# Will this change to a Trainium2 kernel pass its check?

The kernel runs 3 model parts in a row (gte, moonl, ernie) on the 8 cores of one Trainium2 chip. It is written with Tile and Bass and kept as a source tree under src/, which a build step joins into one file. The check builds it, runs it in the instruction-level simulator with the race detector on, and compares the outputs with a reference. The source before the change passes.

## The change

~~~diff
--- a/src/common/exchange.py
+++ b/src/common/exchange.py
@@ -2,7 +2,8 @@
 ARMS = 128
 SENT = 16
 FIRST_BITS = {1: 16, 2: 16, 3: 16, 4: 8, 5: 8, 6: 8, 7: 8}
-FIRST_GOT = sum(FIRST_BITS.values())
+FIRST_GOT_BY_DIE = [sum(n for r, n in FIRST_BITS.items() if r // 4 == d) for d in range(2)]
+FIRST_GOT = sum(FIRST_GOT_BY_DIE)
 GOT = 16
 def to_all(k, dst, src, arrived, sent, kind, pattern, **sizes):
     k.nc.gpsimd.remote_dma_broadcast_einops(dst, src, remote_sem=arrived, local_sem=sent, sizes=sizes or None, **{kind: pattern})
@@ -25,13 +26,16 @@
     first = PhysicalAddress.from_phys(logical_to_physical_core_id(arm.logical - arm.logical % 8))
     return first, get_dma_mask_from_physical(arm.pa.phys, first.phys)
 def to_first(k, slots, src, arrived):
+    pair = arrived if isinstance(arrived, tuple) else (arrived,)
+    gains = FIRST_GOT_BY_DIE if len(pair) > 1 else [FIRST_GOT]
     for arm in k.nc.gpsimd.switch_core_id(n=ARMS):
         r = arm.logical % 8
         if r:
             first, mask = route_to_first(arm)
             assert mask.bit_count() == FIRST_BITS[r], (arm.logical, mask)
-            k.nc.gpsimd.remote_dma(slots[r], src, remote_sem=arrived, local_sem=k.s.sent, pid=first.pnc, routing_id=first.rid, dma_engine_mask=mask)
-            k.nc.gpsimd.sem_inc(arrived, FIRST_GOT)
+            k.nc.gpsimd.remote_dma(slots[r], src, remote_sem=pair[r // 4 % len(pair)], local_sem=k.s.sent, pid=first.pnc, routing_id=first.rid, dma_engine_mask=mask)
+            for sem, n in zip(pair, gains):
+                k.nc.gpsimd.sem_inc(sem, n)
         if r == 0 or FIRST_BITS[r] < SENT:
             k.nc.gpsimd.sem_inc(k.s.sent, SENT - FIRST_BITS.get(r, 0))
 
--- a/src/common/fill.py
+++ b/src/common/fill.py
@@ -9,6 +9,8 @@
     def __call__(self, n):
         for _ in range(n):
             self.taken += next(self.steps, self) is not self
+    def beat(self, i, every):
+        self(i % every == every - 1)
     def to(self, n):
         self(n - self.taken)
     def rest(self):
--- a/src/common/sems.py
+++ b/src/common/sems.py
@@ -8,11 +8,11 @@
     "mtd", "op", "gt", "up", "ga", "hd", "dn", "pt", "su",
     "ro", "mt8", "mtp", "mtc", "lt", "la", "lx", "lz", "ltt", "rk", "rq", "qx", "lp", "kn", "ke", "qo_d", "qo_a", "ko", "rx", "y1", "y3",
     "fh", "fg", "fa", "fd", "fp", "fs", "mz",
-    "kp", "kev_a", "kev_d", "eq", "er", "erp", "es", "em", "emp", "ew", "ev", "en", "eo", "er2", "er3", "ex", "eg", "eh", "ed", "ef", "ey",
+    "kp", "kev_a", "kev_d", "ep", "er", "em", "ew", "en", "er3", "ex", "eh", "ed", "ef", "ey",
     "rwp", "rw", "rwa",
-    "hi", "xa", "xx1", "xp1_1", "xp1_2", "xp1_3", "l0", "xk", "xl", "xn", "xr", "xm", "xx2", "xp2_1", "xp2_2", "xp2_3", "l1", "xf1", "xp3_1", "xp3_2", "xp3_3", "xo", "xh", "x2A", "xf", "sent",
+    "hi", "xa", "xx1", "xp1_1", "xp1_2", "xp1_3", "l0", "xk", "xl", "xn", "xr", "xm", "xx2", "xp2_1", "xp2_2", "xp2_3", "l1", "l1b", "xf1", "xp3_1", "xp3_2", "xp3_3", "xo", "xh", "x2A", "xf", "sent",
     "s_mix", "s_x1", "s_part", "s_lat", "s_mmix", "s_h2", "s_mpart", "s_f1", "s_f2",
-    "done0", "done1", "done2",
+    "done0", "done1", "done1b", "done2",
 )
 def make(tc):
     s = SimpleNamespace(**{n: tc.alloc_semaphore(n) for n in NAMES})
--- a/src/ernie/attn.py
+++ b/src/ernie/attn.py
@@ -1,6 +1,6 @@
 from src.common.isa import ACT, ALU, AX, spread
 from src.common.stream import landed
-from src.ernie.config import COLS, NK, SCALE, SEQ, SPLIT
+from src.ernie.config import COLS, LESS, MAXIMA, MIXED, NEW_LESS, NK, SCALE, SCORES, SEQ, SPLIT, SUMS
 PARTS = ((6, 0, SPLIT), (7, SPLIT, NK - SPLIT))
 def bank(k, part):
     b, _, n = PARTS[part]
@@ -17,44 +17,46 @@
         pe.matmul(new[:, 8 * j : 8 * j + 8], e.eq6[:, 8, j : j + 1].to_broadcast([128, 128]), q, start=j == 0, stop=j == SEQ - 1)
     for part, (_, first, n) in enumerate(PARTS):
         for t in range(n):
+            k.fill(1)
             for j in range(SEQ):
                 last = pe.matmul(bank(k, part)[:, t, 8 * j : 8 * j + 8], e.kT[:, 11 * j + first + t, :], e.eq6[:, 0:8, j], start=t == 0 and j == 0, stop=t == n - 1 and j == SEQ - 1)
-        last.then_inc(s.es, 1)
+        last.then_inc(s.ep, 1)
     k.fill(6)
     pe.wait_ge(s.em, 4)
-    pe.transpose(k.bank.f32(4, 128, rows=(0, COLS)), e.m1[:], k.c.id_f[:]).then_inc(s.emp, 1)
+    pe.transpose(k.bank.f32(4, 128, rows=(0, COLS)), e.m1[:], k.c.id_f[:]).then_inc(s.ep, 1)
     k.fill(4)
     pe.wait_ge(s.em, 6)
     for part, (_, _, n) in enumerate(PARTS):
-        pe.matmul(bank(k, part), k.c.ones[:COLS, :], spread(e.dg[:], 1, n), start=False, stop=True, skip_group_check=True).then_inc(s.emp, 1)
-    pe.matmul(new, k.c.ones[:COLS, :], e.dg[:], start=False, stop=True, skip_group_check=True).then_inc(s.emp, 1)
+        pe.matmul(bank(k, part), k.c.ones[:COLS, :], spread(e.dg[:], 1, n), start=False, stop=True, skip_group_check=True).then_inc(s.ep, 1)
+    pe.matmul(new, k.c.ones[:COLS, :], e.dg[:], start=False, stop=True, skip_group_check=True).then_inc(s.ep, 1)
     k.fill(5)
     pe.wait_ge(s.ew, 2)
     for t in range(NK):
         last = pe.matmul(k.bank.f32(4, COLS), k.c.ones[:], e.pT[:, t, :], start=t == 0, stop=t == NK - 1)
-    last.then_inc(s.ev, 1)
+    last.then_inc(s.ep, 1)
     for j in range(SEQ):
+        k.fill(1)
         for t in range(NK):
             last = pe.matmul(k.bank.f32(6, COLS)[:, 8 * j : 8 * j + 8], e.vc[:, j, t, :], e.pT[:, t, 8 * j : 8 * j + 8], start=t == 0, stop=t == NK - 1)
-    last.then_inc(s.ev, 1)
-    k.fill(3)
+    last.then_inc(s.ep, 1)
+    k.fill.to(96)
 def act(k):
     act, e, s = k.nc.scalar, k.e, k.s
     for part, (_, first, n) in enumerate(PARTS):
-        act.wait_ge(s.emp, 2 + part)
+        act.wait_ge(s.ep, LESS[part])
         act.activation(e.pT[:, first : first + n, :], bank(k, part), ACT.Exp, scale=SCALE).then_inc(s.ew, 1)
-    act.wait_ge(s.emp, 4)
+    act.wait_ge(s.ep, NEW_LESS)
     act.activation(e.pn[:], k.bank.f32(5, COLS), ACT.Exp, scale=SCALE).then_inc(s.ew, 1)
 def dve(k):
     dve, e, s = k.nc.vector, k.e, k.s
     for part, dst in enumerate((e.m1, e.m2)):
-        dve.wait_ge(s.es, part + 1)
+        dve.wait_ge(s.ep, SCORES[part])
         dve.tensor_reduce(dst[:], bank(k, part).rearrange("p t c -> p c t"), axis=AX.X, op=ALU.max).then_inc(s.em, 1)
     dve.wait_ge(s.em, 1)
     dve.tensor_tensor(e.m1[:], e.m1[:], k.bank.f32(5, COLS), op=ALU.max).then_inc(s.em, 1)
     dve.wait_ge(s.em, 3)
     dve.tensor_tensor(e.m1[:], e.m1[:], e.m2[:], op=ALU.max).then_inc(s.em, 1)
-    dve.wait_ge(s.emp, 1)
+    dve.wait_ge(s.ep, MAXIMA)
     dve.tensor_reduce(e.m3[:], k.bank.f32(4, 128, rows=(0, COLS)), axis=AX.X, op=ALU.max).then_inc(s.em, 1)
     dve.wait_ge(s.em, 5)
     dve.tensor_scalar(e.dg[:], k.c.id[:COLS, :COLS], e.m3[:], -1.0, op0=ALU.mult, op1=ALU.mult).then_inc(s.em, 1)
@@ -63,11 +65,11 @@
     groups = lambda ap: ap.rearrange("p (j g) -> p j g", g=8)
     dve.wait_ge(s.ew, 3)
     dve.tensor_tensor(groups(e.pvn[:]), groups(e.pn[:]), spread(e.qk[:, 9, :], 2, 8), op=ALU.mult).then_inc(s.en, 1)
-    dve.wait_ge(s.ev, 1)
+    dve.wait_ge(s.ep, SUMS)
     dve.tensor_tensor(e.tot[:], k.bank.f32(4, COLS), e.pn[:], op=ALU.add).then_inc(s.en, 1)
     dve.wait_ge(s.en, 2)
     dve.reciprocal(e.tot[:], e.tot[:]).then_inc(s.en, 1)
-    dve.wait_ge(s.ev, 2)
+    dve.wait_ge(s.ep, MIXED)
     dve.tensor_tensor(e.pvn[:], k.bank.f32(6, COLS), e.pvn[:], op=ALU.add).then_inc(s.en, 1)
     dve.wait_ge(s.en, 4)
     dve.tensor_tensor(e.emix[:], e.pvn[:], e.tot[:], op=ALU.mult).then_inc(s.en, 1)
--- a/src/ernie/config.py
+++ b/src/ernie/config.py
@@ -4,4 +4,5 @@
 SPLIT = 6
 FT = 3
 SCALE = 0.088388348
+PROJ, SWAP, SCORES, MAXIMA, LESS, NEW_LESS, SUMS, MIXED, OUT, ROWS, TURNED, GATE, UP, DOWN, TOTAL = 1, 2, (3, 4), 5, (6, 7), 8, 9, 10, 11, 12, 13, 14, 15, 16, 17
 
--- a/src/ernie/mlp.py
+++ b/src/ernie/mlp.py
@@ -2,7 +2,7 @@
 from src.common.exchange import FIRST_GOT
 from src.common.isa import ACT, ALU
 from src.common.stream import landed
-from src.ernie.config import FT
+from src.ernie.config import DOWN, FT, GATE, TOTAL, UP
 def pe(k):
     pe, e, s = k.nc.tensor, k.e, k.s
     for name in ("ewg", "ewu", "ewd"):
@@ -13,25 +13,25 @@
         for f in range(FT):
             for t in range(8):
                 last = pe.matmul(out[:, f], w[:, t, f * 128 : f * 128 + 128], e.h2A[:, t, :], start=t == 0, stop=t == 7)
-        last.then_inc(s.eg, 1)
+        last.then_inc(s.ep, 1)
     pe.wait_ge(s.eh, 2)
     y = k.bank.f32(7, 192).rearrange("p (t n) -> p t n", t=8)
     for m in range(8):
         for f in range(FT):
             last = pe.matmul(y[:, m, :], e.ewd[:, f, m * 128 : m * 128 + 128], e.ehid[:, f, :], start=f == 0, stop=f == FT - 1)
-    last.then_inc(s.ed, 1)
+    last.then_inc(s.ep, 1)
 def act(k):
     act, e, s = k.nc.scalar, k.e, k.s
-    act.wait_ge(s.eg, 1)
+    act.wait_ge(s.ep, GATE)
     act.activation(e.eact[:], k.bank.f32(4, 72), ACT.Silu).then_inc(s.eh, 1)
-    act.wait_ge(s.ed, 1)
+    act.wait_ge(s.ep, DOWN)
     act.copy(e.epart[:], k.bank.f32(7, 192)).then_inc(s.ed, 1)
 def dve(k):
     dve, e, s = k.nc.vector, k.e, k.s
-    dve.wait_ge(s.eg, 2)
+    dve.wait_ge(s.ep, UP)
     dve.wait_ge(s.eh, 1)
     dve.tensor_tensor(e.ehid[:].rearrange("p f n -> p (f n)"), e.eact[:], k.bank.f32(5, 72), op=ALU.mult).then_inc(s.eh, 1)
-    dve.wait_ge(s.ed, 2)
+    dve.wait_ge(s.ed, 1)
     dve.tensor_copy(e.parts[:, 0, :], e.epart[:]).then_inc(s.ef, 1)
 def clear(k):
     k.nc.gpsimd.wait_ge(k.s.ko, 2)
@@ -42,7 +42,7 @@
     k.nc.gpsimd.wait_ge(k.s.ones, 7)
 def pool(k):
     e, s = k.e, k.s
-    k.nc.gpsimd.wait_ge(s.ed, 2)
+    k.nc.gpsimd.wait_ge(s.ed, 1)
     exchange.to_first(k, [e.parts[:, r, :] for r in range(8)], e.epart[:], s.xf)
 def finish_pe(k):
     pe, e, s = k.nc.tensor, k.e, k.s
@@ -50,8 +50,8 @@
     pe.wait_ge(s.xf, FIRST_GOT)
     for r in range(8):
         last = pe.matmul(k.bank.f32(6, 192), k.c.id[:], e.parts[:, r, :], start=r == 0, stop=r == 7)
-    last.then_inc(s.ey, 1)
-    pe.wait_ge(s.ey, 2)
+    last.then_inc(s.ep, 1)
+    pe.wait_ge(s.ey, 1)
     for half in range(2):
         for t in range(4):
             last = pe.transpose(k.bank.bf(4 + half, 512, rows=(0, 24))[:, t * 128 : t * 128 + 128], e.yT[:, 4 * half + t, :], k.c.id[:])
@@ -59,7 +59,7 @@
 def finish_dve(k):
     dve, e, s = k.nc.vector, k.e, k.s
     dve.wait_ge(s.x2A, FIRST_GOT)
-    dve.wait_ge(s.ey, 1)
+    dve.wait_ge(s.ep, TOTAL)
     out = e.yT[:].rearrange("p t (i r) -> p t r i", i=3)
     dve.tensor_tensor(out, k.bank.f32(6, 192).rearrange("p (t r i) -> p t r i", t=8, r=8), e.x2A[:].rearrange("p r (t i) -> p t r i", t=8), op=ALU.add).then_inc(s.ey, 1)
     dve.wait_ge(s.rwp, 4)
--- a/src/ernie/oproj.py
+++ b/src/ernie/oproj.py
@@ -4,6 +4,7 @@
 from src.common.isa import ACT, ALU, cast, spread
 from src.common.norms import act_rstd
 from src.common.stream import landed
+from src.ernie.config import OUT, ROWS, TURNED
 def out(k):
     return k.bank.f32(7, 48).rearrange("p (t n) -> p t n", t=8)
 def pe(k):
@@ -13,22 +14,22 @@
     for m in range(8):
         for g in range(8):
             last = pe.matmul(out(k)[:, m, :], e.ewo[:, g, m * 128 : m * 128 + 128], e.emix[:, g::8], start=g == 0, stop=g == 7)
-    last.then_inc(s.eo, 1)
-    k.fill(18)
+    last.then_inc(s.ep, 1)
+    k.fill(48)
     pe.wait_ge(s.nq, 6)
     for t in range(8):
         last = pe.matmul(k.bank.f32(5, 3), k.c.ones[:], e.esq2[:, t, :], start=t == 0, stop=t == 7)
     last.then_inc(s.ns, 1)
-    k.fill(6)
+    k.fill(24)
     pe.wait_ge(s.no, 7)
     for t in range(8):
         last = pe.transpose(k.bank.bf(4, 1024, rows=(0, 3))[:, t * 128 : t * 128 + 128], e.eh2[:, t, :], k.c.id[:])
-    last.then_inc(s.er2, 1)
-    k.fill.to(192)
+    last.then_inc(s.ep, 1)
+    k.fill.rest()
     pe.wait_ge(s.xh, GOT)
     for t in range(8):
         last = pe.transpose(k.bank.bf(6, 192)[:, 24 * t : 24 * t + 24], e.h2R[:, t * 128 : t * 128 + 128], k.c.id[:24, :24])
-    last.then_inc(s.er2, 1)
+    last.then_inc(s.ep, 1)
 def act(k):
     act, e, s = k.nc.scalar, k.e, k.s
     act.wait_ge(s.ex, 3)
@@ -37,7 +38,7 @@
     act_rstd(k, k.bank.f32(5, 3), 1024, k.c.eps[:, 1:2], 5, e.ers2[:])
 def dve(k):
     dve, e, s = k.nc.vector, k.e, k.s
-    dve.wait_ge(s.eo, 1)
+    dve.wait_ge(s.ep, OUT)
     dve.tensor_copy(e.xoS[:], out(k)[:, :, 3:6]).then_inc(s.ex, 1)
     dve.tensor_tensor(e.ex2[:], out(k)[:, :, 0:3], e.x6[:, 0], op=ALU.add).then_inc(s.ex, 1)
     dve.wait_ge(s.ex, 2)
@@ -51,11 +52,11 @@
     dve.tensor_tensor(e.eh2[:], e.exg2[:], spread(e.ers2[:], 1, 8), op=ALU.mult).then_inc(s.no, 1)
 def dve_rows(k):
     dve, e, s = k.nc.vector, k.e, k.s
-    dve.wait_ge(s.er2, 1)
+    dve.wait_ge(s.ep, ROWS)
     dve.tensor_copy(e.hrow[:], k.bank.bf(4, 1024, rows=(0, 3))).then_inc(s.er3, 1)
 def dve_all(k):
     dve, e, s = k.nc.vector, k.e, k.s
-    dve.wait_ge(s.er2, 2)
+    dve.wait_ge(s.ep, TURNED)
     dve.tensor_copy(e.h2A[:].rearrange("p t n -> p (t n)"), k.bank.bf(6, 192)).then_inc(s.er3, 1)
 def pool(k):
     pool, e, s = k.nc.gpsimd, k.e, k.s
--- a/src/ernie/qkv.py
+++ b/src/ernie/qkv.py
@@ -2,6 +2,7 @@
 from src.common.isa import ACT, ALU, cast, spread
 from src.common.norms import act_rstd
 from src.common.stream import landed
+from src.ernie.config import PROJ, SWAP
 def act(k):
     act, e, s = k.nc.scalar, k.e, k.s
     act.wait_ge(s.y3, 1)
@@ -23,10 +24,11 @@
         w, first = ((e.ewq, 128 * j), (e.ewk, 0), (e.ewv, 0))[max(0, j - 7)]
         for t in range(8):
             last = pe.matmul(ps[:, j], w[:, t, first : first + 128], e.eh6[:, :, t, :], start=t == 0, stop=t == 7)
-    last.then_inc(s.eq, 1)
+            k.fill.beat(t, 5)
+    last.then_inc(s.ep, 1)
     k.fill(3)
     pe.wait_ge(s.er, 1)
-    pe.matmul(k.bank.f32(5, 54), k.c.swap_f[:], e.qk[:, 0:9].rearrange("p j n -> p (j n)"), start=True, stop=True).then_inc(s.erp, 1)
+    pe.matmul(k.bank.f32(5, 54), k.c.swap_f[:], e.qk[:, 0:9].rearrange("p j n -> p (j n)"), start=True, stop=True).then_inc(s.ep, 1)
     k.fill(2)
 def dve(k):
     dve, e, s = k.nc.vector, k.e, k.s
@@ -35,11 +37,11 @@
     dve.wait_ge(s.ng, 5)
     dve.wait_ge(s.nr, 5)
     dve.tensor_tensor(e.eh6[:], e.exg[:], spread(e.ers[:].rearrange("p (s n) -> p s n", s=2), 2, 8), op=ALU.mult).then_inc(s.no, 1)
-    dve.wait_ge(s.eq, 1)
+    dve.wait_ge(s.ep, PROJ)
     dve.tensor_copy(e.qk[:].rearrange("p j n -> p (j n)"), k.bank.f32(4, 60)).then_inc(s.er, 1)
     dve.wait_ge(s.er, 1)
     dve.tensor_scalar(e.et[:], e.qk[:, 0:9], k.c.ecs[:, 0:1], None, op0=ALU.mult).then_inc(s.er, 1)
     dve.wait_ge(s.er, 2)
-    dve.wait_ge(s.erp, 1)
+    dve.wait_ge(s.ep, SWAP)
     dve.scalar_tensor_tensor(e.eq6[:].rearrange("p j n -> p (j n)"), k.bank.f32(5, 54), k.c.ecs[:, 1:2], e.et[:].rearrange("p j n -> p (j n)"), op0=ALU.mult, op1=ALU.add).then_inc(s.er, 1)
 
--- a/src/moonl/first.py
+++ b/src/moonl/first.py
@@ -45,6 +45,7 @@
     for f in range(len(HIDDEN)):
         for i in range(8):
             last = pe.matmul(out[:, i], m.mwd[:, f, i * 128 : i * 128 + 128], m.fhid[:, f, :], start=f == 0 and i == 0, stop=f == len(HIDDEN) - 1 and i == 7)
+        k.fill(1)
     last.then_inc(s.fd, 1)
     k.fill(24)
 def act(k):
--- a/src/moonl/plan.py
+++ b/src/moonl/plan.py
@@ -1,6 +1,6 @@
 from src.common.arena import ACTS, ACTS_END, END, KB, LAND, LAND_END, W1, W2, W3, stack
 from src.common.isa import BF, F32, P
-KEEP = stack(LAND + 16 * KB, LAND_END, ("land1", (64, 8, 1024), BF), ("latA", (P, 8, 2, 64), BF), ("krA", (96, 8, 64), BF), ("qA", (96, 8, 128), BF))
+KEEP = stack(LAND + 16 * KB, LAND_END, ("land1", (64, 4, 1024), BF), ("land1b", (64, 4, 1024), BF), ("latA", (P, 8, 2, 64), BF), ("krA", (96, 8, 64), BF), ("qA", (96, 8, 128), BF))
 MLP = {**stack(W1, W2, ("mwd", (P, 6, 1024), BF)), **stack(W2, W3, ("mwg", (P, 8, 704), BF), ("mwu", (P, 8, 704), BF))}
 OUT = stack(W3 + 34 * KB, END, ("mwo", (P, 8, 1024), BF))
 IN = stack(W3, W3 + 34 * KB, ("wq9", (P, 9, 12, 128), BF), ("wkv", (P, 8, 288), BF), ("lift", (P, 2, 2, 128), BF), ("tab", (64, 2, 16), BF), ("tab8", (64, 2, 8, 16), BF))
--- a/src/moonl/rows.py
+++ b/src/moonl/rows.py
@@ -1,4 +1,7 @@
 from src.common import exchange
+from src.common.exchange import FIRST_GOT_BY_DIE
+def landing(k, r):
+    return (k.m.land1, k.m.land1b)[r // 4][:, r % 4, :]
 def half(k, x):
     return k.bank.bf(2 + x, 512, rows=(0, 64))
 def pe(k):
@@ -19,9 +22,15 @@
     dve, m, s = k.nc.vector, k.m, k.s
     dve.wait_ge(s.rw, 3)
     dve.wait_ge(s.rwa, 1)
-    dve.tensor_copy(m.land1[:, 0, :], m.mrows[:]).then_inc(s.rw, 1)
+    dve.tensor_copy(landing(k, 0), m.mrows[:]).then_inc(s.rw, 1)
 def pool(k):
     k.nc.gpsimd.wait_ge(k.s.rw, 3)
     k.nc.gpsimd.wait_ge(k.s.rwa, 1)
-    exchange.to_first(k, [k.m.land1[:, r, :] for r in range(8)], k.m.mrows[:], k.s.l1)
+    exchange.to_first(k, [landing(k, r) for r in range(8)], k.m.mrows[:], (k.s.l1, k.s.l1b))
+def pool_done(k):
+    pool, s = k.nc.gpsimd, k.s
+    pool.wait_ge(s.rw, 4)
+    for arrived, n, done in ((s.l1, FIRST_GOT_BY_DIE[0], s.done1), (s.l1b, FIRST_GOT_BY_DIE[1], s.done1b)):
+        pool.wait_ge(arrived, n)
+        pool.sem_inc(done, 1)
 
--- a/src/schedule.py
+++ b/src/schedule.py
@@ -38,9 +38,8 @@
     items += [gate(s.s_lat, 4 * SENT), gate(s.mz, 1)] + m_loads.down_w(k) + e_loads.key_value_w(k)
     items += [gate(s.kev_a, 8), gate(s.kev_d, 9)] + e_loads.queries(k)
     items += [gate(s.s_mmix, SENT)] + values
-    out = e_loads.out_w(k)
-    items += [gate(s.s_f1, 3 * SENT), gate(s.s_h2, 3 * SENT)] + out[:2]
-    items += [gate(s.s_f2, 4 * SENT)] + out[2:] + e_loads.gate_w(k) + e_loads.down_w(k) + e_loads.up_w(k)
+    items += [gate(s.s_f2, 4 * SENT)] + e_loads.out_w(k)
+    items += e_loads.gate_w(k) + e_loads.up_w(k) + e_loads.down_w(k)
     return items
 def sp(k):
     nc, s = k.nc, k.s
@@ -78,13 +77,10 @@
     m_oproj.pool(k)
     m_first.pool(k)
     e_oproj.pool(k)
-    m_mlp.pool(k, (0, 1))
+    m_mlp.pool(k, (0, 1, 2))
     e_mlp.pool(k)
-    m_mlp.pool(k, (2,))
     m_rows.pool(k)
-    nc.gpsimd.wait_ge(s.rw, 4)
-    nc.gpsimd.wait_ge(s.l1, FIRST_GOT)
-    nc.gpsimd.sem_inc(s.done1, 1)
+    m_rows.pool_done(k)
     for sem, sends in ((s.s_mpart, 3), (s.s_f1, 3), (s.s_f2, 4), (s.sent, 7)):
         nc.gpsimd.wait_ge(sem, sends * SENT)
 def pe(k):
@@ -117,7 +113,6 @@
     e_attn.pe(k)
     e_oproj.pe(k)
     e_mlp.pe(k)
-    k.fill.rest()
     m_rows.pe(k)
     e_mlp.finish_pe(k)
 def act(k):
@@ -139,12 +134,10 @@
     e_qkv.act(k)
     m_mlp.act_up(k, (0,))
     e_attn.act(k)
-    m_mlp.act_up(k, (1,))
+    m_mlp.act_up(k, (1, 2))
     e_oproj.act(k)
-    m_mlp.act_up(k, (2,), back=False)
-    m_mlp.act_parts(k, (0, 1))
+    m_mlp.act_parts(k, (0, 1, 2))
     e_mlp.act(k)
-    m_mlp.act_parts(k, (2,))
     m_rows.act(k)
     e_mlp.finish_act(k)
 def dve(k):
@@ -167,10 +160,9 @@
     e_attn.dve(k)
     m_mlp.dve_up(k, (0,))
     e_attn.dve_mix(k)
+    m_mlp.dve_up(k, (1, 2))
     e_oproj.dve(k)
-    m_mlp.dve_up(k, (1,))
     e_oproj.dve_rows(k)
-    m_mlp.dve_up(k, (2,))
     e_oproj.dve_all(k)
     e_mlp.dve(k)
     m_mlp.dve_sum(k, (0, 1, 2))
@@ -185,15 +177,18 @@
     s = k.s
     k.ga, k.ma = g_attn.describe(k), m_attn.describe(k)
     placed = [t[:] for part in (k.c, k.g, k.m, k.e) for t in vars(part).values()] + [k.bank.all[:]]
-    rows = {s.done0: k.g.land0[:], s.done1: k.m.land1[:]}
+    rows = {s.done0: k.g.land0[:], s.done1: k.m.land1[:], s.done1b: k.m.land1b[:]}
     done = {(sem, 1): [t] for sem, t in rows.items()} | {(s.done2, 2): [t for t in placed if all(t.tensor.name != r.tensor.name for r in rows.values())]}
     with tc.tile_critical(name="layers", done=done):
         for program in (sp, pool, pe, act, dve):
             program(k)
     out = outs[0][:, :].rearrange("(j r) d -> j r d", r=8)
+    out1 = outs[1][:, :].rearrange("(i r) d -> i r d", r=8)
     with tc.If(k.pid == 0):
-        nc.sync.dma_start(out[16:80], k.g.land0[0:64])
-        nc.sync.dma_start(out[0:16], k.g.land0[64:80])
-        nc.sync.dma_start(outs[1][:, :].rearrange("(i r) d -> i r d", r=8), k.m.land1[:])
+        for r in range(8):
+            nc.sync.dma_start(out[16:80, r], k.g.land0[0:64, r])
+            nc.sync.dma_start(out[0:16, r], k.g.land0[64:80, r])
+        for r in range(8):
+            nc.sync.dma_start(out1[:, r], m_rows.landing(k, r))
     nc.scalar.dma_start(outs[2][:, :], k.e.erows[:])
 
~~~

## Review

The diff merges several ernie semaphores into ep, splits the moonl landing, reorders engine programs and moves filler steps. What order do loads, sp and the start of pool in src/schedule.py have?

~~~text
$ cat -n src/schedule.py | sed -n '1,80p'
1	from types import SimpleNamespace
2	from src.common import arena, attention, consts, params, sems, stream
3	from src.common import exchange, fill, warm
4	from src.common.exchange import FIRST_GOT, SENT
5	from src.ernie import attn as e_attn
6	from src.ernie import keys as e_keys
7	from src.ernie import loads as e_loads
8	from src.ernie import mlp as e_mlp
9	from src.ernie import oproj as e_oproj
10	from src.ernie import plan as e_plan
11	from src.ernie import qkv as e_qkv
12	from src.gte import attn as g_attn
13	from src.gte import loads as g_loads
14	from src.gte import mlp as g_mlp
15	from src.gte import oproj as g_oproj
16	from src.gte import plan as g_plan
17	from src.gte import qkv as g_qkv
18	from src.gte import rows as g_rows
19	from src.gte import turn as g_turn
20	from src.moonl import attn as m_attn
21	from src.moonl import first as m_first
22	from src.moonl import inp as m_inp
23	from src.moonl import lift as m_lift
24	from src.moonl import loads as m_loads
25	from src.moonl import mlp as m_mlp
26	from src.moonl import oproj as m_oproj
27	from src.moonl import plan as m_plan
28	from src.moonl import proj as m_proj
29	from src.moonl import reorder as m_reorder
30	from src.moonl import rows as m_rows
31	def loads(k):
32	    s, gate = k.s, stream.gate
33	    values = e_loads.values(k)
34	    items = g_loads.own(k) + g_loads.up_w(k) + g_loads.down_w(k) + m_loads.queries(k)
35	    items += [gate(s.s_mix, 2 * SENT)] + m_loads.latent(k)
36	    items += [gate(s.s_x1, 3 * SENT)] + m_loads.out_w(k) + m_loads.gate_up_w(k)
37	    items += [gate(s.s_part, 3 * SENT), gate(s.dn, 4)] + e_loads.keys(k)
38	    items += [gate(s.s_lat, 4 * SENT), gate(s.mz, 1)] + m_loads.down_w(k) + e_loads.key_value_w(k)
39	    items += [gate(s.kev_a, 8), gate(s.kev_d, 9)] + e_loads.queries(k)
40	    items += [gate(s.s_mmix, SENT)] + values
41	    out = e_loads.out_w(k)
42	    items += [gate(s.s_f1, 3 * SENT), gate(s.s_h2, 3 * SENT)] + out[:2]
43	    items += [gate(s.s_f2, 4 * SENT)] + out[2:] + e_loads.gate_w(k) + e_loads.down_w(k) + e_loads.up_w(k)
44	    return items
45	def sp(k):
46	    nc, s = k.nc, k.s
47	    first = g_loads.inputs(k) + g_loads.out_w(k) + g_loads.gate_w(k)
48	    stream.issue(k, first, window=sems.RING)
49	    k.pid = nc.sync.partition_id()
50	    rest = loads(k)
51	    k.at = stream.places(first + rest)
52	    stream.issue(k, rest, len(first))
53	    nc.sync.wait_ge(s.rw, 2)
54	    nc.sync.wait_ge(s.l0, FIRST_GOT)
55	    nc.sync.nop().then_inc(s.done0, 1)
56	def pool(k):
57	    nc, s = k.nc, k.s
58	    consts.pool(k)
59	    g_qkv.pool_fill(k)
60	    g_qkv.pool(k, k.g.wkh, k.g.wk, "wk")
61	    g_turn.pool(k)
62	    g_qkv.pool(k, k.g.wqh, k.g.wq, "wq")
63	    exchange.hello(k)
64	    consts.pool_loads(k)
65	    attention.pool(k, k.ga)
66	    g_attn.pool(k)
67	    g_oproj.pool(k)
68	    m_reorder.pool(k)
69	    m_first.pool_clear(k)
70	    g_mlp.pool(k)
71	    m_inp.pool(k)
72	    m_proj.pool(k)
73	    m_lift.pool(k)
74	    g_rows.pool(k)
75	    attention.pool(k, k.ma)
76	    e_mlp.clear(k)
77	    m_attn.pool(k)
78	    m_oproj.pool(k)
79	    m_first.pool(k)
80	    e_oproj.pool(k)
~~~

Lines 1-80 of src/schedule.py were shown. What follows for pe, act and dve?

~~~text
$ cat -n src/schedule.py | sed -n '80,159p'
80	    e_oproj.pool(k)
81	    m_mlp.pool(k, (0, 1))
82	    e_mlp.pool(k)
83	    m_mlp.pool(k, (2,))
84	    m_rows.pool(k)
85	    nc.gpsimd.wait_ge(s.rw, 4)
86	    nc.gpsimd.wait_ge(s.l1, FIRST_GOT)
87	    nc.gpsimd.sem_inc(s.done1, 1)
88	    for sem, sends in ((s.s_mpart, 3), (s.s_f1, 3), (s.s_f2, 4), (s.sent, 7)):
89	        nc.gpsimd.wait_ge(sem, sends * SENT)
90	def pe(k):
91	    k.pid_pe = k.nc.tensor.partition_id()
92	    k.nc.tensor.wait_ge(k.s.ones, 1)
93	    warm.keep(k, 6, 7)
94	    g_turn.pe(k, (0, 1, 2))
95	    g_turn.pe_biases(k)
96	    g_qkv.pe(k, 0)
97	    g_turn.pe(k, (3, 4))
98	    g_turn.pe_tables(k)
99	    g_qkv.pe(k, 1)
100	    g_qkv.pe(k, 2)
101	    g_qkv.pe_values(k)
102	    g_attn.pe(k, k.ga)
103	    g_turn.pe_own(k)
104	    params.pe(k)
105	    g_oproj.pe(k)
106	    g_mlp.pe(k)
107	    m_inp.pe(k)
108	    m_proj.pe(k)
109	    g_rows.pe(k)
110	    e_keys.pe(k)
111	    m_lift.pe(k)
112	    m_attn.pe(k, k.ma)
113	    m_oproj.pe(k)
114	    k.fill.give(m_mlp.steps(k))
115	    m_first.pe(k)
116	    e_qkv.pe(k)
117	    e_attn.pe(k)
118	    e_oproj.pe(k)
119	    e_mlp.pe(k)
120	    k.fill.rest()
121	    m_rows.pe(k)
122	    e_mlp.finish_pe(k)
123	def act(k):
124	    consts.act_loads(k)
125	    k.nc.scalar.preload_act_table_set("natural_log_exp_and_others")
126	    g_turn.act(k)
127	    g_qkv.act(k)
128	    attention.act(k, k.ga)
129	    g_turn.act_own(k)
130	    g_oproj.act(k)
131	    g_mlp.act(k)
132	    m_inp.act(k)
133	    m_proj.act(k)
134	    e_keys.act(k)
135	    m_lift.act(k)
136	    attention.act(k, k.ma)
137	    m_oproj.act(k)
138	    m_first.act(k)
139	    e_qkv.act(k)
140	    m_mlp.act_up(k, (0,))
141	    e_attn.act(k)
142	    m_mlp.act_up(k, (1,))
143	    e_oproj.act(k)
144	    m_mlp.act_up(k, (2,), back=False)
145	    m_mlp.act_parts(k, (0, 1))
146	    e_mlp.act(k)
147	    m_mlp.act_parts(k, (2,))
148	    m_rows.act(k)
149	    e_mlp.finish_act(k)
150	def dve(k):
151	    k.pid_dve = k.nc.vector.partition_id()
152	    g_turn.dve(k)
153	    g_qkv.dve(k)
154	    attention.dve(k, k.ga)
155	    params.dve(k)
156	    g_oproj.dve(k)
157	    g_mlp.dve(k)
158	    m_inp.dve(k)
159	    m_proj.dve(k)
~~~

The lines showed pe, act and part of dve. In the change, m_mlp.act_up for group 2 moves ahead of e_oproj.act on the scalar engine, where group 1 already stood. Which order has dve after line 159, and how are done and outputs formed?

~~~text
$ cat -n src/schedule.py | sed -n '159,202p'
159	    m_proj.dve(k)
160	    g_rows.dve(k)
161	    e_keys.dve(k)
162	    m_lift.dve(k)
163	    attention.dve(k, k.ma)
164	    m_oproj.dve(k)
165	    m_first.dve(k)
166	    e_qkv.dve(k)
167	    e_attn.dve(k)
168	    m_mlp.dve_up(k, (0,))
169	    e_attn.dve_mix(k)
170	    e_oproj.dve(k)
171	    m_mlp.dve_up(k, (1,))
172	    e_oproj.dve_rows(k)
173	    m_mlp.dve_up(k, (2,))
174	    e_oproj.dve_all(k)
175	    e_mlp.dve(k)
176	    m_mlp.dve_sum(k, (0, 1, 2))
177	    m_mlp.dve_last(k)
178	    m_rows.dve(k)
179	    m_rows.dve_land(k)
180	    e_mlp.finish_dve(k)
181	def run(tc, ins, outs):
182	    nc = tc.nc
183	    k = SimpleNamespace(tc=tc, nc=nc, ins=ins, outs=outs, s=sems.make(tc), bank=arena.Banks(nc), tables=consts.tables(nc), fill=fill.Fill())
184	    k.c, k.g, k.m, k.e = (arena.place(nc, p) for p in (consts.PLAN, g_plan.PLAN, m_plan.PLAN, e_plan.PLAN))
185	    s = k.s
186	    k.ga, k.ma = g_attn.describe(k), m_attn.describe(k)
187	    placed = [t[:] for part in (k.c, k.g, k.m, k.e) for t in vars(part).values()] + [k.bank.all[:]]
188	    rows = {s.done0: k.g.land0[:], s.done1: k.m.land1[:]}
189	    done = {(sem, 1): [t] for sem, t in rows.items()} | {(s.done2, 2): [t for t in placed if all(t.tensor.name != r.tensor.name for r in rows.values())]}
190	    with tc.tile_critical(name="layers", done=done):
191	        for program in (sp, pool, pe, act, dve):
192	            program(k)
193	    out = outs[0][:, :].rearrange("(j r) d -> j r d", r=8)
194	    with tc.If(k.pid == 0):
195	        nc.sync.dma_start(out[16:80], k.g.land0[0:64])
196	        nc.sync.dma_start(out[0:16], k.g.land0[64:80])
197	        nc.sync.dma_start(outs[1][:, :].rearrange("(i r) d -> i r d", r=8), k.m.land1[:])
198	    nc.scalar.dma_start(outs[2][:, :], k.e.erows[:])
~~~

The pe, act, pool and dve orders in src/schedule.py are known. How does m_mlp.steps of src/moonl/mlp.py yield its filler matmuls, and which semaphores does it wait on?

~~~text
$ cat -n src/moonl/mlp.py | sed -n '1,80p'
1	from src.common import exchange, mlp, norms
2	from src.common.exchange import GOT
3	from src.common.isa import ALU
4	from src.moonl.config import CFG
5	G0, D0, P0 = 6, 4, 3
6	def steps(k):
7	    pe, m, s = k.nc.tensor, k.m, k.s
8	    pe.wait_ge(s.no, 5)
9	    pe.wait_ge(s.xx2, 3 * GOT)
10	    for g in range(len(CFG.GROUPS)):
11	        yield from mlp.up_steps(k, CFG, m.h2[:], m.mwg, m.mwu, g, G0)
12	    yield from mlp.down_steps(k, CFG, m.mhid, m.mwd, G0)
13	def act_up(k, groups, back=True):
14	    k.nc.scalar.preload_act_table(CFG.FUNC)
15	    for g in groups:
16	        mlp.up_act(k, CFG, k.m.mact, g, G0)
17	    if back:
18	        k.nc.scalar.preload_act_table_set(norms.TABLES)
19	def act_parts(k, runs):
20	    for j in runs:
21	        mlp.part_act(k, CFG, k.m.mpart, j, D0)
22	def dve_up(k, groups):
23	    for g in groups:
24	        mlp.up_dve(k, CFG, k.m.mact, k.m.mhid, g, G0)
25	def dve_sum(k, runs):
26	    m, s = k.m, k.s
27	    mlp.sum_dve(k, CFG, m.x2[:].rearrange("p t n -> p (t n)"), m.mrecv, m.mu[:], (s.xp2_1, s.xp2_2, s.xp2_3), 3, runs)
28	def dve_last(k):
29	    dve, m, s = k.nc.vector, k.m, k.s
30	    dve.wait_ge(s.su, 6)
31	    dve.wait_ge(s.dn, D0 + 4)
32	    dve.tensor_tensor(m.y1T[:].rearrange("p t n -> p (t n)"), mlp.out(k, CFG, 0), m.mu[:], op=ALU.add).then_inc(s.y1, 1)
33	def pool(k, runs):
34	    m, s = k.m, k.s
35	    for j in runs:
36	        x = CFG.ORDER[j]
37	        k.nc.gpsimd.wait_ge(s.pt, P0 + j + 1)
38	        exchange.to_die(k, [(x, m.mrecv[:, x - 1], m.mpart[:, x - 1], (s.xp2_1, s.xp2_2, s.xp2_3)[x - 1])], s.s_mpart)
~~~

src/moonl/mlp.py was shown: steps waits no and xx2, then up and down steps, and G0, D0, P0 are 6, 4, 3. Which banks, semaphores and yield points do up_steps, down_steps, up_act, up_dve and part_act have?

~~~text
$ cat -n src/common/mlp.py | sed -n '1,80p'
1	from src.common.isa import ALU
2	SLOTS = 4
3	def bank(k, cfg, b, j):
4	    n = SLOTS * cfg.TOK
5	    return k.bank.f32(b, n, at=j * n)
6	def whole(k, cfg, b, g):
7	    return k.bank.f32(b, len(cfg.GROUPS[g]) * SLOTS * cfg.TOK)
8	def out(k, cfg, slot):
9	    return k.bank.f32(cfg.DOWN + slot, cfg.KT * cfg.TOK)
10	def up_steps(k, cfg, xp, wg, wu, g, g0):
11	    pe, s = k.nc.tensor, k.s
12	    if g >= 2:
13	        pe.wait_ge(s.hd, g0 + g - 1)
14	    for w, b, sem in ((wg, g % 2, s.gt), (wu, 2 + g % 2, s.up)):
15	        for j, f in enumerate(cfg.GROUPS[g]):
16	            first = cfg.TILES[f]
17	            dst = bank(k, cfg, b, j).rearrange("p (s n) -> p s n", s=SLOTS)
18	            for t in range(cfg.KT):
19	                last = pe.matmul(dst, w[:, t, first : first + 128], xp[:, :, t, :], start=t == 0, stop=t == cfg.KT - 1)
20	                if t == cfg.KT - 1 and f == cfg.GROUPS[g][-1]:
21	                    last.then_inc(sem, 1)
22	                yield
23	def up_act(k, cfg, buf, g, g0):
24	    act, s = k.nc.scalar, k.s
25	    src = whole(k, cfg, g % 2, g)
26	    act.wait_ge(s.gt, g0 + g + 1)
27	    if g >= 2:
28	        act.wait_ge(s.hd, g0 + g - 1)
29	    act.activation(buf[:, g % 2, : src.shape[1]], src, cfg.FUNC).then_inc(s.ga, 1)
30	def up_dve(k, cfg, buf, hid, g, g0):
31	    dve, s = k.nc.vector, k.s
32	    src, tiles = whole(k, cfg, 2 + g % 2, g), cfg.GROUPS[g]
33	    dve.wait_ge(s.up, g0 + g + 1)
34	    dve.wait_ge(s.ga, g0 + g + 1)
35	    dst = hid[:, tiles[0] : tiles[-1] + 1, :].rearrange("p m n -> p (m n)")
36	    dve.tensor_tensor(dst, buf[:, g % 2, : src.shape[1]], src, op=ALU.mult).then_inc(s.hd, 1)
37	def down_steps(k, cfg, hid, wd, g0):
38	    pe, s = k.nc.tensor, k.s
39	    for slot in cfg.ORDER:
40	        ps = out(k, cfg, slot)
41	        for g, tiles in enumerate(cfg.GROUPS):
42	            if slot == cfg.ORDER[0]:
43	                pe.wait_ge(s.hd, g0 + (max(g + 1, len(cfg.GROUPS) - 1) if cfg.DOWN < 4 else g + 1))
44	            for f in tiles:
45	                for m in range(cfg.KT):
46	                    last = pe.matmul(ps[:, m * cfg.TOK : (m + 1) * cfg.TOK], wd[:, f, m * 128 : (m + 1) * 128], hid[:, f, slot * cfg.TOK : (slot + 1) * cfg.TOK],
47	                                     start=f == 0 and m == 0, stop=f == len(cfg.TILES) - 1 and m == cfg.KT - 1)
48	                    if f == len(cfg.TILES) - 1 and m == cfg.KT - 1:
49	                        last.then_inc(s.dn, 1)
50	                    yield
51	def part_act(k, cfg, part, j, d0):
52	    act, s = k.nc.scalar, k.s
53	    x = cfg.ORDER[j]
54	    act.wait_ge(s.dn, d0 + j + 1)
55	    act.copy(part[:, x - 1], out(k, cfg, x)).then_inc(s.pt, 1)
56	def sum_dve(k, cfg, x, recv, u, arrived, u0, runs=range(SLOTS - 1)):
57	    dve, s = k.nc.vector, k.s
58	    for j in runs:
59	        slot = cfg.ORDER[j]
60	        dve.wait_ge(arrived[slot - 1], 16)
61	        if j:
62	            dve.wait_ge(s.su, u0 + j)
63	        dve.tensor_tensor(u, u if j else x, recv[:, slot - 1], op=ALU.add).then_inc(s.su, 1)
~~~

The wait positions of up_steps, down_steps, up_act, up_dve and part_act are known. Before the yields are counted, how does Fill in src/common/fill.py count steps taken, and what do to and rest do when the steps are exhausted?

~~~text
$ cat -n src/common/fill.py | sed -n '1,30p'
1	def run(steps):
2	    for _ in steps:
3	        pass
4	class Fill:
5	    def __init__(self):
6	        self.give(iter(()))
7	    def give(self, steps):
8	        self.steps, self.taken = steps, 0
9	    def __call__(self, n):
10	        for _ in range(n):
11	            self.taken += next(self.steps, self) is not self
12	    def to(self, n):
13	        self(n - self.taken)
14	    def rest(self):
15	        run(self.steps)
~~~

What do the ernie attention programs in src/ernie/attn.py do line by line, in particular banks 4 to 7 and the waits before their reuse?

~~~text
$ cat -n src/ernie/attn.py | sed -n '1,76p'
1	from src.common.isa import ACT, ALU, AX, spread
2	from src.common.stream import landed
3	from src.ernie.config import COLS, NK, SCALE, SEQ, SPLIT
4	PARTS = ((6, 0, SPLIT), (7, SPLIT, NK - SPLIT))
5	def bank(k, part):
6	    b, _, n = PARTS[part]
7	    return k.bank.f32(b, COLS * n).rearrange("p (t c) -> p t c", c=COLS)
8	def pe(k):
9	    pe, e, s = k.nc.tensor, k.e, k.s
10	    landed(k, pe, "vc")
11	    pe.wait_ge(s.er, 3)
12	    pe.wait_ge(s.kev_d, 9)
13	    pe.wait_ge(s.kev_a, 8)
14	    new = k.bank.f32(5, COLS)
15	    for j in range(SEQ):
16	        q = e.eq6[:, 0:8, j]
17	        pe.matmul(new[:, 8 * j : 8 * j + 8], e.eq6[:, 8, j : j + 1].to_broadcast([128, 128]), q, start=j == 0, stop=j == SEQ - 1)
18	    for part, (_, first, n) in enumerate(PARTS):
19	        for t in range(n):
20	            for j in range(SEQ):
21	                last = pe.matmul(bank(k, part)[:, t, 8 * j : 8 * j + 8], e.kT[:, 11 * j + first + t, :], e.eq6[:, 0:8, j], start=t == 0 and j == 0, stop=t == n - 1 and j == SEQ - 1)
22	        last.then_inc(s.es, 1)
23	    k.fill(6)
24	    pe.wait_ge(s.em, 4)
25	    pe.transpose(k.bank.f32(4, 128, rows=(0, COLS)), e.m1[:], k.c.id_f[:]).then_inc(s.emp, 1)
26	    k.fill(4)
27	    pe.wait_ge(s.em, 6)
28	    for part, (_, _, n) in enumerate(PARTS):
29	        pe.matmul(bank(k, part), k.c.ones[:COLS, :], spread(e.dg[:], 1, n), start=False, stop=True, skip_group_check=True).then_inc(s.emp, 1)
30	    pe.matmul(new, k.c.ones[:COLS, :], e.dg[:], start=False, stop=True, skip_group_check=True).then_inc(s.emp, 1)
31	    k.fill(5)
32	    pe.wait_ge(s.ew, 2)
33	    for t in range(NK):
34	        last = pe.matmul(k.bank.f32(4, COLS), k.c.ones[:], e.pT[:, t, :], start=t == 0, stop=t == NK - 1)
35	    last.then_inc(s.ev, 1)
36	    for j in range(SEQ):
37	        for t in range(NK):
38	            last = pe.matmul(k.bank.f32(6, COLS)[:, 8 * j : 8 * j + 8], e.vc[:, j, t, :], e.pT[:, t, 8 * j : 8 * j + 8], start=t == 0, stop=t == NK - 1)
39	    last.then_inc(s.ev, 1)
40	    k.fill(3)
41	def act(k):
42	    act, e, s = k.nc.scalar, k.e, k.s
43	    for part, (_, first, n) in enumerate(PARTS):
44	        act.wait_ge(s.emp, 2 + part)
45	        act.activation(e.pT[:, first : first + n, :], bank(k, part), ACT.Exp, scale=SCALE).then_inc(s.ew, 1)
46	    act.wait_ge(s.emp, 4)
47	    act.activation(e.pn[:], k.bank.f32(5, COLS), ACT.Exp, scale=SCALE).then_inc(s.ew, 1)
48	def dve(k):
49	    dve, e, s = k.nc.vector, k.e, k.s
50	    for part, dst in enumerate((e.m1, e.m2)):
51	        dve.wait_ge(s.es, part + 1)
52	        dve.tensor_reduce(dst[:], bank(k, part).rearrange("p t c -> p c t"), axis=AX.X, op=ALU.max).then_inc(s.em, 1)
53	    dve.wait_ge(s.em, 1)
54	    dve.tensor_tensor(e.m1[:], e.m1[:], k.bank.f32(5, COLS), op=ALU.max).then_inc(s.em, 1)
55	    dve.wait_ge(s.em, 3)
56	    dve.tensor_tensor(e.m1[:], e.m1[:], e.m2[:], op=ALU.max).then_inc(s.em, 1)
57	    dve.wait_ge(s.emp, 1)
58	    dve.tensor_reduce(e.m3[:], k.bank.f32(4, 128, rows=(0, COLS)), axis=AX.X, op=ALU.max).then_inc(s.em, 1)
59	    dve.wait_ge(s.em, 5)
60	    dve.tensor_scalar(e.dg[:], k.c.id[:COLS, :COLS], e.m3[:], -1.0, op0=ALU.mult, op1=ALU.mult).then_inc(s.em, 1)
61	def dve_mix(k):
62	    dve, e, s = k.nc.vector, k.e, k.s
63	    groups = lambda ap: ap.rearrange("p (j g) -> p j g", g=8)
64	    dve.wait_ge(s.ew, 3)
65	    dve.tensor_tensor(groups(e.pvn[:]), groups(e.pn[:]), spread(e.qk[:, 9, :], 2, 8), op=ALU.mult).then_inc(s.en, 1)
66	    dve.wait_ge(s.ev, 1)
67	    dve.tensor_tensor(e.tot[:], k.bank.f32(4, COLS), e.pn[:], op=ALU.add).then_inc(s.en, 1)
68	    dve.wait_ge(s.en, 2)
69	    dve.reciprocal(e.tot[:], e.tot[:]).then_inc(s.en, 1)
70	    dve.wait_ge(s.ev, 2)
71	    dve.tensor_tensor(e.pvn[:], k.bank.f32(6, COLS), e.pvn[:], op=ALU.add).then_inc(s.en, 1)
72	    dve.wait_ge(s.en, 4)
73	    dve.tensor_tensor(e.emix[:], e.pvn[:], e.tot[:], op=ALU.mult).then_inc(s.en, 1)
~~~

Which waits and buffers does src/ernie/oproj.py use on each engine, including pool with its exchange?

~~~text
$ cat -n src/ernie/oproj.py | sed -n '1,75p'
1	from src.common import exchange
2	from src.common.consts import col
3	from src.common.exchange import GOT
4	from src.common.isa import ACT, ALU, cast, spread
5	from src.common.norms import act_rstd
6	from src.common.stream import landed
7	def out(k):
8	    return k.bank.f32(7, 48).rearrange("p (t n) -> p t n", t=8)
9	def pe(k):
10	    pe, e, s = k.nc.tensor, k.e, k.s
11	    landed(k, pe, "ewo")
12	    pe.wait_ge(s.en, 5)
13	    for m in range(8):
14	        for g in range(8):
15	            last = pe.matmul(out(k)[:, m, :], e.ewo[:, g, m * 128 : m * 128 + 128], e.emix[:, g::8], start=g == 0, stop=g == 7)
16	    last.then_inc(s.eo, 1)
17	    k.fill(18)
18	    pe.wait_ge(s.nq, 6)
19	    for t in range(8):
20	        last = pe.matmul(k.bank.f32(5, 3), k.c.ones[:], e.esq2[:, t, :], start=t == 0, stop=t == 7)
21	    last.then_inc(s.ns, 1)
22	    k.fill(6)
23	    pe.wait_ge(s.no, 7)
24	    for t in range(8):
25	        last = pe.transpose(k.bank.bf(4, 1024, rows=(0, 3))[:, t * 128 : t * 128 + 128], e.eh2[:, t, :], k.c.id[:])
26	    last.then_inc(s.er2, 1)
27	    k.fill.to(192)
28	    pe.wait_ge(s.xh, GOT)
29	    for t in range(8):
30	        last = pe.transpose(k.bank.bf(6, 192)[:, 24 * t : 24 * t + 24], e.h2R[:, t * 128 : t * 128 + 128], k.c.id[:24, :24])
31	    last.then_inc(s.er2, 1)
32	def act(k):
33	    act, e, s = k.nc.scalar, k.e, k.s
34	    act.wait_ge(s.ex, 3)
35	    act.activation(e.esq2[:], e.ex2[:], ACT.Square).then_inc(s.nq, 1)
36	    act.wait_ge(s.ns, 8)
37	    act_rstd(k, k.bank.f32(5, 3), 1024, k.c.eps[:, 1:2], 5, e.ers2[:])
38	def dve(k):
39	    dve, e, s = k.nc.vector, k.e, k.s
40	    dve.wait_ge(s.eo, 1)
41	    dve.tensor_copy(e.xoS[:], out(k)[:, :, 3:6]).then_inc(s.ex, 1)
42	    dve.tensor_tensor(e.ex2[:], out(k)[:, :, 0:3], e.x6[:, 0], op=ALU.add).then_inc(s.ex, 1)
43	    dve.wait_ge(s.ex, 2)
44	    dve.wait_ge(s.xo, GOT)
45	    dve.tensor_tensor(e.ex2[:], e.ex2[:], e.xoR[:], op=ALU.add).then_inc(s.ex, 1)
46	    dve.wait_ge(s.ex, 3)
47	    dve.tensor_tensor(e.exg2[:], e.ex2[:], cast(col(k, "ernie_g_m"), 3), op=ALU.mult).then_inc(s.ng, 1)
48	    dve.tensor_copy(e.x2A[:, 0, :], e.ex2[:].rearrange("p t n -> p (t n)")).then_inc(s.ef, 1)
49	    dve.wait_ge(s.ng, 6)
50	    dve.wait_ge(s.nr, 6)
51	    dve.tensor_tensor(e.eh2[:], e.exg2[:], spread(e.ers2[:], 1, 8), op=ALU.mult).then_inc(s.no, 1)
52	def dve_rows(k):
53	    dve, e, s = k.nc.vector, k.e, k.s
54	    dve.wait_ge(s.er2, 1)
55	    dve.tensor_copy(e.hrow[:], k.bank.bf(4, 1024, rows=(0, 3))).then_inc(s.er3, 1)
56	def dve_all(k):
57	    dve, e, s = k.nc.vector, k.e, k.s
58	    dve.wait_ge(s.er2, 2)
59	    dve.tensor_copy(e.h2A[:].rearrange("p t n -> p (t n)"), k.bank.bf(6, 192)).then_inc(s.er3, 1)
60	def pool(k):
61	    pool, e, s = k.nc.gpsimd, k.e, k.s
62	    flat = lambda t: t[:].rearrange("p t n -> p (t n)")
63	    pool.wait_ge(s.ex, 1)
64	    exchange.to_partner(k, e.xoR[:], e.xoS[:], s.xo, s.sent)
65	    pool.wait_ge(s.er3, 1)
66	    exchange.to_all(k, e.h2R[:], e.hrow[:], s.xh, s.sent, "repeat", "R i n -> S (R i) n")
67	    exchange.to_first(k, [e.x2A[:, r, :] for r in range(8)], flat(e.ex2), s.x2A)
~~~

Fill counts each yield, and up_steps lines 12-13 wait for hd at g0+g-1 for group 2. Hazards opened: (a) filler reaches group 2 before dve_up(0) on DVE, (b) ep count order, (c) land1 split and to_first pair counts, (d) reordered act, dve, pool. How many fills does qkv pe take?

~~~text
$ cat -n src/ernie/qkv.py | sed -n '1,50p'
1	from src.common.consts import col
2	from src.common.isa import ACT, ALU, cast, spread
3	from src.common.norms import act_rstd
4	from src.common.stream import landed
5	def act(k):
6	    act, e, s = k.nc.scalar, k.e, k.s
7	    act.wait_ge(s.y3, 1)
8	    act.activation(e.esq[:], e.x6[:], ACT.Square).then_inc(s.nq, 1)
9	    act.wait_ge(s.ns, 7)
10	    act_rstd(k, k.bank.f32(7, 6), 1024, k.c.eps[:, 1:2], 4, e.ers[:])
11	def pe(k):
12	    pe, e, s = k.nc.tensor, k.e, k.s
13	    pe.wait_ge(s.nq, 5)
14	    for t in range(8):
15	        last = pe.matmul(k.bank.f32(7, 6).rearrange("p (s n) -> p s n", s=2), k.c.ones[:], e.esq[:, :, t, :], start=t == 0, stop=t == 7)
16	    last.then_inc(s.ns, 1)
17	    k.fill(6)
18	    for name in ("ewk", "ewv", "ewq"):
19	        landed(k, pe, name)
20	    pe.wait_ge(s.no, 6)
21	    ps = k.bank.f32(4, 60).rearrange("p (j s n) -> p j s n", j=10, s=2)
22	    for j in range(10):
23	        w, first = ((e.ewq, 128 * j), (e.ewk, 0), (e.ewv, 0))[max(0, j - 7)]
24	        for t in range(8):
25	            last = pe.matmul(ps[:, j], w[:, t, first : first + 128], e.eh6[:, :, t, :], start=t == 0, stop=t == 7)
26	    last.then_inc(s.eq, 1)
27	    k.fill(3)
28	    pe.wait_ge(s.er, 1)
29	    pe.matmul(k.bank.f32(5, 54), k.c.swap_f[:], e.qk[:, 0:9].rearrange("p j n -> p (j n)"), start=True, stop=True).then_inc(s.erp, 1)
30	    k.fill(2)
31	def dve(k):
32	    dve, e, s = k.nc.vector, k.e, k.s
33	    dve.wait_ge(s.y3, 1)
34	    dve.tensor_tensor(e.exg[:], e.x6[:], spread(cast(col(k, "ernie_g_a"), 3), 1, 2), op=ALU.mult).then_inc(s.ng, 1)
35	    dve.wait_ge(s.ng, 5)
36	    dve.wait_ge(s.nr, 5)
37	    dve.tensor_tensor(e.eh6[:], e.exg[:], spread(e.ers[:].rearrange("p (s n) -> p s n", s=2), 2, 8), op=ALU.mult).then_inc(s.no, 1)
38	    dve.wait_ge(s.eq, 1)
39	    dve.tensor_copy(e.qk[:].rearrange("p j n -> p (j n)"), k.bank.f32(4, 60)).then_inc(s.er, 1)
40	    dve.wait_ge(s.er, 1)
41	    dve.tensor_scalar(e.et[:], e.qk[:, 0:9], k.c.ecs[:, 0:1], None, op0=ALU.mult).then_inc(s.er, 1)
42	    dve.wait_ge(s.er, 2)
43	    dve.wait_ge(s.erp, 1)
44	    dve.scalar_tensor_tensor(e.eq6[:].rearrange("p j n -> p (j n)"), k.bank.f32(5, 54), k.c.ecs[:, 1:2], e.et[:].rearrange("p j n -> p (j n)"), op0=ALU.mult, op1=ALU.add).then_inc(s.er, 1)
~~~

Hazard (a) depends on the taken count. Which HIDDEN loop and fills does m_first.pe in src/moonl/first.py have, and on which waits does it stand?

~~~text
$ cat -n src/moonl/first.py | sed -n '1,75p'
1	from src.common import exchange
2	from src.common.exchange import GOT
3	from src.common.isa import ALU, BF, spread
4	from src.common.norms import TABLES
5	from src.common.stream import landed
6	from src.moonl.config import CFG, FIRST, HIDDEN
7	SLOT = (1, 0, 2, 3)
8	OWN = SLOT.index(0)
9	N = 8 * FIRST
10	COLS = len(SLOT) * FIRST
11	def normed(k):
12	    return k.m.hF[:, :, 0 : N // 2].bitcast(BF).rearrange("p b (t n) -> p b t n", t=8)
13	def residual(k):
14	    return k.m.hF[:, :, N // 2 : N // 2 + N]
15	def down(k):
16	    return k.bank.f32(6, 8 * COLS).rearrange("p (m b n) -> p b m n", m=8, b=len(SLOT))
17	def columns(ap):
18	    return ap.rearrange("p (t n) -> p t n", t=8)
19	def dve_copy(k):
20	    k.nc.vector.tensor_copy(columns(residual(k)[:, OWN]), k.m.x2[:, :, 0:FIRST]).then_inc(k.s.fh, 1)
21	def dve_norm(k):
22	    m, s = k.m, k.s
23	    k.nc.vector.tensor_tensor(normed(k)[:, OWN], m.xg2[:, :, 0:FIRST], spread(m.rs2[:, 0:FIRST], 1, 8), op=ALU.mult).then_inc(s.fh, 1)
24	def pool_send(k):
25	    m, s = k.m, k.s
26	    k.nc.gpsimd.wait_ge(s.fh, 2)
27	    exchange.to_die(k, [(x, m.hF[:, SLOT.index(x)], m.hF[:, OWN], s.xf1) for x in range(1, 4)], s.s_f1)
28	def pool_clear(k):
29	    k.nc.gpsimd.wait_ge(k.s.op, 1)
30	    k.nc.gpsimd.memset(k.m.mwd[:, 5], 0.0).then_inc(k.s.mz, 1)
31	def pe(k):
32	    pe, m, s = k.nc.tensor, k.m, k.s
33	    for name in ("mwg", "mwu", "mwd"):
34	        landed(k, pe, name)
35	    pe.wait_ge(s.fh, 2)
36	    pe.wait_ge(s.xf1, 3 * GOT)
37	    for w, b in ((m.mwg, 4), (m.mwu, 5)):
38	        out = k.bank.f32(b, len(HIDDEN) * COLS).rearrange("p (f b n) -> p f b n", f=len(HIDDEN), b=len(SLOT))
39	        for f, first in enumerate(HIDDEN):
40	            for t in range(8):
41	                last = pe.matmul(out[:, f], w[:, t, first : first + 128], normed(k)[:, :, t, :], start=t == 0, stop=t == 7)
42	        last.then_inc(s.fg, 1)
43	    pe.wait_ge(s.fa, 2)
44	    out = k.bank.f32(6, 8 * COLS).rearrange("p (m c) -> p m c", m=8)
45	    for f in range(len(HIDDEN)):
46	        for i in range(8):
47	            last = pe.matmul(out[:, i], m.mwd[:, f, i * 128 : i * 128 + 128], m.fhid[:, f, :], start=f == 0 and i == 0, stop=f == len(HIDDEN) - 1 and i == 7)
48	    last.then_inc(s.fd, 1)
49	    k.fill(24)
50	def act(k):
51	    act, m, s = k.nc.scalar, k.m, k.s
52	    act.preload_act_table(CFG.FUNC)
53	    act.wait_ge(s.fg, 1)
54	    act.activation(m.fact[:], k.bank.f32(4, len(HIDDEN) * COLS), CFG.FUNC).then_inc(s.fa, 1)
55	    act.preload_act_table_set(TABLES)
56	def dve(k):
57	    dve, m, s = k.nc.vector, k.m, k.s
58	    dve.wait_ge(s.fg, 2)
59	    dve.wait_ge(s.fa, 1)
60	    dve.tensor_tensor(m.fhid[:].rearrange("p f c -> p (f c)"), m.fact[:], k.bank.f32(5, len(HIDDEN) * COLS), op=ALU.mult).then_inc(s.fa, 1)
61	    dve.wait_ge(s.fd, 1)
62	    dve.tensor_copy(m.fpart[:].rearrange("p b (m n) -> p b m n", m=8), down(k)).then_inc(s.fp, 1)
63	    for j, x in enumerate((0, 1)):
64	        b = SLOT.index(x)
65	        dve.tensor_tensor(columns(m.fu[:, j]), columns(residual(k)[:, b]), down(k)[:, b], op=ALU.add).then_inc(s.fs, 1)
66	    flat = lambda ap: ap.rearrange("p j n -> p (j n)")
67	    for x in range(1, 4):
68	        dve.wait_ge(s.fs, x + 1)
69	        dve.wait_ge((s.xp3_1, s.xp3_2, s.xp3_3)[x - 1], 2 * GOT if x == 3 else GOT)
70	        out = k.e.x6[:].rearrange("p j t n -> p (j t n)") if x == 3 else flat(m.fu[:])
71	        dve.tensor_tensor(out, flat(m.fu[:]), flat(m.frecv[:, x - 1]), op=ALU.add).then_inc(s.y3 if x == 3 else s.fs, 1)
72	def pool(k):
73	    m, s = k.m, k.s
74	    k.nc.gpsimd.wait_ge(s.fp, 1)
75	    two, three = SLOT.index(2), SLOT.index(3)
~~~

Hazard (a) depends on constants too. What are NK and SPLIT for ernie and KT, TOK, HIDDEN and GROUPS for moonl in the config files?

~~~text
$ grep -rnE '^(NK|SEQ|SPLIT|COLS|KT|TOK|FT|FIRST|HIDDEN|GROUPS|CFG|.*NK.*=)' src
src/gte/config.py:3:KT = 6
src/gte/config.py:4:TOK = 80
src/gte/config.py:5:HIDDEN = [128 * f for f in range(6)]
src/gte/config.py:6:GROUPS = [(f,) for f in range(6)]
src/gte/config.py:10:CFG = SimpleNamespace(KT=KT, TOK=TOK, TILES=HIDDEN, GROUPS=GROUPS, FUNC=FUNC, DOWN=4, ORDER=(1, 2, 3, 0))
src/gte/qkv.py:4:BANKS = ((4, 5), (6, 7), (0, 1))
src/gte/qkv.py:5:VBANKS = ((2, (0, 1)), (3, (2, 3)), (4, (4,)))
src/ernie/config.py:2:COLS = SEQ * GROUP
src/ernie/config.py:3:NK = 11
src/ernie/config.py:4:SPLIT = 6
src/ernie/config.py:5:FT = 3
src/ernie/keys.py:2:GROUPS = [list(range(g, min(g + 4, 66))) for g in range(0, 66, 4)]
src/moonl/first.py:10:COLS = len(SLOT) * FIRST
src/moonl/config.py:3:KT, TOK = 8, 64
src/moonl/config.py:4:HIDDEN = [128 * f for f in range(5)] + [576]
src/moonl/config.py:5:GROUPS = [(0, 1), (2, 3), (4, 5)]
src/moonl/config.py:6:FIRST = 3
src/moonl/config.py:10:CFG = SimpleNamespace(KT=KT, TOK=TOK, TILES=HIDDEN, GROUPS=GROUPS, FUNC=FUNC, DOWN=0, ORDER=(1, 3, 2, 0))
src/moonl/plan.py:22:FIRST = stack(ATT["mix"][0] + KB, ACTS_END, ("hF", (P, 4, 36), F32), ("frecv", (P, 3, 2, 24), BF), ("fact", (P, 72), F32), ("fhid", (P, 6, 12), BF), ("fpart", (P, 4, 24), BF), ("fu", (P, 2, 24), F32))
src/moonl/plan.py:23:FIRST_END = FIRST["fu"][0] + 192
src/common/arena.py:8:BANK = 512
src/common/exchange.py:4:FIRST_BITS = {1: 16, 2: 16, 3: 16, 4: 8, 5: 8, 6: 8, 7: 8}
src/common/exchange.py:5:FIRST_GOT = sum(FIRST_BITS.values())
~~~

With 32 steps per group, old group 2 begins in oproj's fill(18), at the 65th step. The changed counts give 6+24, 6+10+3+2 and 11 before attn's fill(6), so 62, and the fill takes steps 63 to 68. The wait at step 65 needs hd at 7. How many groups does src/gte/mlp.py pass to up_dve?

~~~text
$ cat -n src/gte/mlp.py | sed -n '8,45p'
8	    return ap.rearrange("p (t n) -> p t n", t=6)
9	def pe(k):
10	    pe, g, s = k.nc.tensor, k.g, k.s
11	    for name in ("gwg", "gwu", "gwd"):
12	        landed(k, pe, name)
13	    pe.wait_ge(s.no, 1)
14	    pe.wait_ge(s.nz, 2)
15	    pe.wait_ge(s.nr, 1)
16	    pe.wait_ge(s.xx1, 3 * GOT)
17	    for j in range(6):
18	        fill.run(mlp.up_steps(k, CFG, g.x1T[:], g.wg, g.wu, j, 0))
19	    fill.run(mlp.down_steps(k, CFG, g.hid, g.wd, 0))
20	    norms.ln_pe(k, 1, 0, g.zb[:], g.sq[:], sums(k, 0), 1)
21	    warm.keep(k, 6, 1)
22	def act(k):
23	    act, g, s = k.nc.scalar, k.g, k.s
24	    act.preload_act_table(CFG.FUNC)
25	    for j in range(6):
26	        mlp.up_act(k, CFG, g.act, j, 0)
27	    act.preload_act_table_set(norms.TABLES)
28	    for j in range(3):
29	        mlp.part_act(k, CFG, g.part, j, 0)
30	    norms.ln_act(k, 1, 0, g.c[:], g.sq[:], g.rs[:], sums(k, 0), k.c.eps[:, 0:1])
31	def dve(k):
32	    dve, g, s = k.nc.vector, k.g, k.s
33	    for j in range(6):
34	        mlp.up_dve(k, CFG, g.act, g.hid, j, 0)
35	    dve.wait_ge(s.no, 2)
36	    mlp.sum_dve(k, CFG, g.x1[:].rearrange("p t n -> p (t n)"), g.psum, g.u[:], (s.xp1_1, s.xp1_2, s.xp1_3), 0)
37	    dve.wait_ge(s.su, 3)
38	    dve.wait_ge(s.dn, 4)
39	    norms.ln_dve_sum(k, 1, tiles(k.bank.f32(4, 480)), tiles(g.u[:]), g.zb[:], g.z[:])
40	    norms.ln_dve(k, 1, 0, g.z[:], g.c[:], g.xg[:], g.rs[:], sums(k, 0), col(k, "gte_b_m"), (g.y0T[:],))
41	def pool(k):
42	    g, s = k.g, k.s
43	    for x, arrived in ((1, s.xp1_1), (2, s.xp1_2), (3, s.xp1_3)):
44	        k.nc.gpsimd.wait_ge(s.pt, x)
45	        exchange.to_die(k, [(x, g.psum[:, x - 1], g.part[:, x - 1], arrived)], s.s_part)
~~~

config.py gives NK 11, and gte gives six hd increments, so the wait on hd at 7 needs moonl's group 0 on DVE. That wait falls at step 65, inside steps 63 to 68 of attn's fill(6). The count is 24+6, 6, 10, 3, 2, 11 = 62. Does the changed kernel stop there?

## Verdict

1. The change adds filler: six in first.pe (HIDDEN has six entries), ten in qkv (beat(t, 5) is true at t=4 only, j 0 to 9) and eleven in attn ahead of its fill(6) (NK=11).
2. A group of up_steps yields 2 weights x 2 tiles x 8 = 32 times, so step 65 opens group 2 with the wait on hd at 6+2-1=7 (common/mlp.py 12-13). The six gte groups give 6; dve_up(0) gives the seventh.
3. Before: 24+6+3+2+6+4+5+3=53 steps by the end of attn.pe; step 65 fell into oproj's fill(18), whose en wait (oproj.py 12) follows dve_up(0).
4. Now: 24+6+6+10+3+2+11=62 before attn's fill(6), so step 65 lies in it, ahead of the transpose (attn.py 25). DVE runs e_attn.dve before dve_up(0) (schedule.py 167-168), and e_attn.dve waits for that transpose (MAXIMA, ep 5). PE waits for DVE and DVE for PE: the hazard fires.
5. ep: the diff's increments are on PE, in the order of the config constants, so that count closes.
6. Landing: land1 and land1b are adjacent and equal the old bytes; counts 48 and 32 sum to 80.
7. Open: later act, pool and output-DMA orders, beyond the stall.

Forecast: deadlock.

## The check

~~~text
tile_stack_gte_moonl_ernie.py: 45 modules, 1890 lines
E   concourse.bass_interp.DeadlockException: Deadlock detected!
Core 7 deadlocked waiting for Sem184 (ex), sem=0 is_ge 1 in I-4050
Core 7 deadlocked waiting for Sem244 (DMAHW0_88), sem=0 is_ge 16 in I-9316:  SP EventSemaphore wait:S[DMAHW0_88]>=16  update:S[DMAHW0_88]+=48 layer=timed_kernel
Core 7 deadlocked waiting for Sem178 (ep), sem=4 is_ge 6 in I-8718
Core 7 deadlocked waiting for Sem143 (hd), sem=6 is_ge 7 in I-7998
Core 7 deadlocked waiting for Sem178 (ep), sem=4 is_ge 5 in I-9037
(cores stuck: [0, 1, 2, 3, 4, 5, 6, 7]; every core's waits and its program are in check.log)
1 failed
~~~

## Finding the cause

Core 7 stands at hd 6 of 7 on one engine and ep 4 of 5 on another, the predicted cycle; ex, the DMAHW0_88 semaphore and ep 6 are other waits. Which instructions does check.log give for each of these on core 0?

~~~text
$ grep -rnE 'Core 0 deadlocked|Core 0 .*(hd|ep)|engine.*(hd|ep).*wait' check.log
11889: I-619:  PL br target=__switch_core [WORKER 1] Core 0 deadlocked
11890: Core 0 deadlocked waiting for Sem184 (ex), sem=0 is_ge 1 in instruction I-4050
11891: Core 0 deadlocked waiting for Sem244 (DMAHW0_88), sem=0 is_ge 16 in instruction I-9113
11892: Core 0 deadlocked waiting for Sem178 (ep), sem=4 is_ge 6 in instruction I-8718
11893: Core 0 deadlocked waiting for Sem143 (hd), sem=6 is_ge 7 in instruction I-7998
11894: Core 0 deadlocked waiting for Sem178 (ep), sem=4 is_ge 5 in instruction I-9037
~~~

The cycle is PE at step 65 and DVE at MAXIMA. A cure could move dve_up(0) ahead of e_attn.dve. What does the changed dve order in src/schedule.py now look like?

~~~text
$ cat -n src/schedule.py | sed -n '108,172p'
108	    m_attn.pe(k, k.ma)
109	    m_oproj.pe(k)
110	    k.fill.give(m_mlp.steps(k))
111	    m_first.pe(k)
112	    e_qkv.pe(k)
113	    e_attn.pe(k)
114	    e_oproj.pe(k)
115	    e_mlp.pe(k)
116	    m_rows.pe(k)
117	    e_mlp.finish_pe(k)
118	def act(k):
119	    consts.act_loads(k)
120	    k.nc.scalar.preload_act_table_set("natural_log_exp_and_others")
121	    g_turn.act(k)
122	    g_qkv.act(k)
123	    attention.act(k, k.ga)
124	    g_turn.act_own(k)
125	    g_oproj.act(k)
126	    g_mlp.act(k)
127	    m_inp.act(k)
128	    m_proj.act(k)
129	    e_keys.act(k)
130	    m_lift.act(k)
131	    attention.act(k, k.ma)
132	    m_oproj.act(k)
133	    m_first.act(k)
134	    e_qkv.act(k)
135	    m_mlp.act_up(k, (0,))
136	    e_attn.act(k)
137	    m_mlp.act_up(k, (1, 2))
138	    e_oproj.act(k)
139	    m_mlp.act_parts(k, (0, 1, 2))
140	    e_mlp.act(k)
141	    m_rows.act(k)
142	    e_mlp.finish_act(k)
143	def dve(k):
144	    k.pid_dve = k.nc.vector.partition_id()
145	    g_turn.dve(k)
146	    g_qkv.dve(k)
147	    attention.dve(k, k.ga)
148	    params.dve(k)
149	    g_oproj.dve(k)
150	    g_mlp.dve(k)
151	    m_inp.dve(k)
152	    m_proj.dve(k)
153	    g_rows.dve(k)
154	    e_keys.dve(k)
155	    m_lift.dve(k)
156	    attention.dve(k, k.ma)
157	    m_oproj.dve(k)
158	    m_first.dve(k)
159	    e_qkv.dve(k)
160	    e_attn.dve(k)
161	    m_mlp.dve_up(k, (0,))
162	    e_attn.dve_mix(k)
163	    m_mlp.dve_up(k, (1, 2))
164	    e_oproj.dve(k)
165	    e_oproj.dve_rows(k)
166	    e_oproj.dve_all(k)
167	    e_mlp.dve(k)
168	    m_mlp.dve_sum(k, (0, 1, 2))
169	    m_mlp.dve_last(k)
170	    m_rows.dve(k)
171	    m_rows.dve_land(k)
172	    e_mlp.finish_dve(k)
~~~

The changed act order drops back=False, so ernie's Silu now follows the norm tables. Where does the library name a table load or a preload?

~~~text
$ grep -rnE 'preload_act_table|act_table_load|LoadActFuncSet|ACT_TABLE' lib/concourse
(library or docs, not printed)
~~~

Moving dve_up(0) lets mhid be written sooner. Do the changed fill counts in src/ernie/attn.py, as now in the tree, stand as counted, including the place of the six steps before the transpose?

~~~text
$ cat -n src/ernie/attn.py | sed -n '15,44p'
15	    for j in range(SEQ):
16	        q = e.eq6[:, 0:8, j]
17	        pe.matmul(new[:, 8 * j : 8 * j + 8], e.eq6[:, 8, j : j + 1].to_broadcast([128, 128]), q, start=j == 0, stop=j == SEQ - 1)
18	    for part, (_, first, n) in enumerate(PARTS):
19	        for t in range(n):
20	            k.fill(1)
21	            for j in range(SEQ):
22	                last = pe.matmul(bank(k, part)[:, t, 8 * j : 8 * j + 8], e.kT[:, 11 * j + first + t, :], e.eq6[:, 0:8, j], start=t == 0 and j == 0, stop=t == n - 1 and j == SEQ - 1)
23	        last.then_inc(s.ep, 1)
24	    k.fill(6)
25	    pe.wait_ge(s.em, 4)
26	    pe.transpose(k.bank.f32(4, 128, rows=(0, COLS)), e.m1[:], k.c.id_f[:]).then_inc(s.ep, 1)
27	    k.fill(4)
28	    pe.wait_ge(s.em, 6)
29	    for part, (_, _, n) in enumerate(PARTS):
30	        pe.matmul(bank(k, part), k.c.ones[:COLS, :], spread(e.dg[:], 1, n), start=False, stop=True, skip_group_check=True).then_inc(s.ep, 1)
31	    pe.matmul(new, k.c.ones[:COLS, :], e.dg[:], start=False, stop=True, skip_group_check=True).then_inc(s.ep, 1)
32	    k.fill(5)
33	    pe.wait_ge(s.ew, 2)
34	    for t in range(NK):
35	        last = pe.matmul(k.bank.f32(4, COLS), k.c.ones[:], e.pT[:, t, :], start=t == 0, stop=t == NK - 1)
36	    last.then_inc(s.ep, 1)
37	    for j in range(SEQ):
38	        k.fill(1)
39	        for t in range(NK):
40	            last = pe.matmul(k.bank.f32(6, COLS)[:, 8 * j : 8 * j + 8], e.vc[:, j, t, :], e.pT[:, t, 8 * j : 8 * j + 8], start=t == 0, stop=t == NK - 1)
41	    last.then_inc(s.ep, 1)
42	    k.fill.to(96)
43	def act(k):
44	    act, e, s = k.nc.scalar, k.e, k.s
~~~

Which readers and writers have mk, mv, mq and mhid?

~~~text
$ grep -rnE 'm\.(mk|mv|mq|mhid|latP|mpT)\b' src
src/moonl/mlp.py:12:    yield from mlp.down_steps(k, CFG, m.mhid, m.mwd, G0)
src/moonl/mlp.py:24:        mlp.up_dve(k, CFG, k.m.mact, k.m.mhid, g, G0)
src/moonl/attn.py:14:        nc.tensor.matmul(bank_m(n), m.mq[:, h, 128 * b : keys], m.mk[:, h, 0:keys], start=True, stop=False)
src/moonl/attn.py:18:        nc.tensor.matmul(st, m.mk[:, h, 128 * b : 128 * b + 128], m.mq[:, h, 128 * b :], start=True, stop=False)
src/moonl/attn.py:26:        return [(m.mpT[:, h, b, :n], slice(0, n))]
src/moonl/attn.py:29:            last = nc.tensor.matmul(bank_v(h)[:, qb], m.mpT[:, h, b, 128 * (qb - b) : 128 * (qb - b) + 128], m.mv[:, b, h, :], start=b == 0 and qb == 0, stop=b == BLOCKS - 1)
src/moonl/lift.py:13:            last = pe.matmul(k.bank.f32(h, 512, rows=(0, 64)), m.lift[:, t, h, 0:64], m.latP[:, t, :], start=t == 0, stop=t == 1)
src/moonl/lift.py:18:            last = pe.matmul(k.bank.f32(2, 512)[:, 128 * b : 128 * b + 128].rearrange("p (h e) -> p h e", h=2), m.latP[:, t, b * 128 : b * 128 + 128],
src/moonl/lift.py:25:        act.copy(m.mk[0:64, h, :], k.bank.f32(h, 512, rows=(0, 64))).then_inc(s.ke, 1)
src/moonl/lift.py:28:    act.copy(blocks(m.mq[0:96, 1]), from_cores(m.qA[:, :, 64:128])).then_inc(s.qo_a, 1)
src/moonl/lift.py:33:        dve.tensor_copy(blocks(m.latP[:, t]), from_cores(m.latA[:, :, t])).then_inc(s.lp, 1)
src/moonl/lift.py:36:    dve.tensor_copy(blocks(m.mq[0:96, 0]), from_cores(m.qA[:, :, 0:64])).then_inc(s.qo_d, 1)
src/moonl/lift.py:38:    dve.tensor_copy(m.mv[:, :, :, 0:64], k.bank.f32(2, 512).rearrange("p (b h e) -> p b h e", b=4, h=2)).then_inc(s.vv, 1)
src/moonl/lift.py:41:    pool.memset(m.mv[:, :, :, 64:65], 1.0).then_inc(s.ones, 1)
src/moonl/lift.py:43:    for t in (m.mq, m.mk):
src/moonl/lift.py:48:        pool.tensor_copy(blocks(m.mk[64:96, h]), from_cores(m.krA[64:96])).then_inc(s.ko, 1)
~~~

mhid likely shares its place with tiles of the attention phase. Which instructions in check.log did PE and DVE stand at on core 0?

~~~text
$ grep -rnE 'I-7998|I-9037|I-8718' check.log
19: Core 7 deadlocked waiting for Sem178 (ep), sem=4 is_ge 6 in instruction I-8718
20: Core 7 deadlocked waiting for Sem143 (hd), sem=6 is_ge 7 in instruction I-7998
21: Core 7 deadlocked waiting for Sem178 (ep), sem=4 is_ge 5 in instruction I-9037
2440: Core 6 deadlocked waiting for Sem178 (ep), sem=4 is_ge 6 in instruction I-8718
2441: Core 6 deadlocked waiting for Sem143 (hd), sem=6 is_ge 7 in instruction I-7998
2442: Core 6 deadlocked waiting for Sem178 (ep), sem=4 is_ge 5 in instruction I-9037
9773: Core 5 deadlocked waiting for Sem178 (ep), sem=4 is_ge 6 in instruction I-8718
9774: Core 5 deadlocked waiting for Sem143 (hd), sem=6 is_ge 7 in instruction I-7998
9775: Core 5 deadlocked waiting for Sem178 (ep), sem=4 is_ge 5 in instruction I-9037
11629: Core 2 deadlocked waiting for Sem178 (ep), sem=4 is_ge 6 in instruction I-8718
11630: Core 2 deadlocked waiting for Sem143 (hd), sem=6 is_ge 7 in instruction I-7998
11631: Core 2 deadlocked waiting for Sem178 (ep), sem=4 is_ge 5 in instruction I-9037
11892: Core 0 deadlocked waiting for Sem178 (ep), sem=4 is_ge 6 in instruction I-8718
11893: Core 0 deadlocked waiting for Sem143 (hd), sem=6 is_ge 7 in instruction I-7998
11894: Core 0 deadlocked waiting for Sem178 (ep), sem=4 is_ge 5 in instruction I-9037
11925: Core 4 deadlocked waiting for Sem178 (ep), sem=4 is_ge 6 in instruction I-8718
11926: Core 4 deadlocked waiting for Sem143 (hd), sem=6 is_ge 7 in instruction I-7998
11927: Core 4 deadlocked waiting for Sem178 (ep), sem=4 is_ge 5 in instruction I-9037
11982: Core 1 deadlocked waiting for Sem178 (ep), sem=4 is_ge 6 in instruction I-8718
11983: Core 1 deadlocked waiting for Sem143 (hd), sem=6 is_ge 7 in instruction I-7998
11984: Core 1 deadlocked waiting for Sem178 (ep), sem=4 is_ge 5 in instruction I-9037
13073: Core 3 deadlocked waiting for Sem178 (ep), sem=4 is_ge 6 in instruction I-8718
13074: Core 3 deadlocked waiting for Sem143 (hd), sem=6 is_ge 7 in instruction I-7998
13075: Core 3 deadlocked waiting for Sem178 (ep), sem=4 is_ge 5 in instruction I-9037
(48 lines in all)
~~~

By the waits in the code, the wait on hd 7 is the PE filler's, the one on ep 5 the DVE reduce's and the one on ep 6 the ACT Exp's; the m.mq, m.mk and m.mv reads found are matmuls. Does running dve_up(0) before e_attn.dve free the stall?

By these waits PE stands at hd 6 of 7 (I-7998), DVE at ep 4 of 5 (I-9037) and the ACT Exp at ep 6 (I-8718). The change's extra filler in first.py, qkv.py and attn.py brings the count to 24+6+6+10+3+2+11=62 before fill(6) in attn.py line 24. Its third step, the 65th, opens group 2 of up_steps and waits for hd 7 (common/mlp.py 13). The seventh increment is moonl's dve_up(0), which schedule.py lines 160-161 put behind e_attn.dve. That program waits for ep MAXIMA, the transpose in attn.py line 26, which PE reaches only after fill(6). Each engine waits for the other. Before the change, 35 steps came before fill(6) and 41 before the transpose, and step 65 came in oproj. ACT runs up_act(0) ahead of e_attn.act, so dve_up(0) can run earlier.

~~~diff
--- a/src/schedule.py
+++ b/src/schedule.py
@@ -157,8 +157,8 @@
     m_oproj.dve(k)
     m_first.dve(k)
     e_qkv.dve(k)
+    m_mlp.dve_up(k, (0,))
     e_attn.dve(k)
-    m_mlp.dve_up(k, (0,))
     e_attn.dve_mix(k)
     m_mlp.dve_up(k, (1, 2))
     e_oproj.dve(k)
~~~

The check likely passes: after e_qkv.dve, up 7 and ga 7 come from steps and an activation that do not wait for e_attn.dve, so hd reaches 7 and step 65 proceeds. The filler and the ep counts stay as changed. The likeliest remaining risk is an order in the later, not yet executed part.

~~~text
tile_stack_gte_moonl_ernie.py: 45 modules, 1890 lines
E   concourse.bass_interp.WorkerRaceCondition: Worker process crashed during simulation: 3 (exit code 1), 5 (exit code 1), 7 (exit code 1), 8 (exit code 1)
E   Worker 3 raised bass_rust.SemaphoreRace: Pool (I-9484) clears semaphore 224:s_h2 from 48 to 0 but is not ordered after these increments of it, which may then land after it:
E     Pool (I-2917) (incremented it to 16)
E     Pool (I-2918) (incremented it to 32)
E     Pool (I-2919) (incremented it to 48)
E   (The other workers' errors are in this exception's `raised`, and on stderr.)
1 failed
~~~

The stall is gone, as hoped; the race detector now names s_h2, incremented by I-2917 to I-2919 on Pool and cleared by I-9484. Which errors did the other workers raise in check.log, on s_h2 alone or on other semaphores too?

~~~text
$ grep -rnE 'SemaphoreRace: |RaceCondition: |raised bass_rust' check.log
29:bass_rust.SemaphoreRace: Pool (I-9484) clears semaphore 224:s_h2 from 48 to 0 but is not ordered after these increments of it, which may then land after it:
46:bass_rust.SemaphoreRace: Pool (I-9484) clears semaphore 224:s_h2 from 48 to 0 but is not ordered after these increments of it, which may then land after it:
63:bass_rust.SemaphoreRace: Pool (I-9484) clears semaphore 224:s_h2 from 48 to 0 but is not ordered after these increments of it, which may then land after it:
80:bass_rust.SemaphoreRace: Pool (I-9484) clears semaphore 224:s_h2 from 48 to 0 but is not ordered after these increments of it, which may then land after it:
97:E   concourse.bass_interp.WorkerRaceCondition: Worker process crashed during simulation: 3 (exit code 1), 5 (exit code 1), 7 (exit code 1), 8 (exit code 1)
98:E   Worker 3 raised bass_rust.SemaphoreRace: Pool (I-9484) clears semaphore 224:s_h2 from 48 to 0 but is not ordered after these increments of it, which may then land after it:
~~~

The old gate on s_h2 in loads is gone from the change. Which lines over the whole of the changed src still name s_h2, s_f1 and the other send semaphores, and which wait remains at the end of pool?

~~~text
$ grep -rnE 's_h2|s_f1|s_f2|s_mpart|s_mmix|s_x1' src
src/gte/oproj.py:54:    exchange.to_die(k, [(x, g.x1T[:, x], g.x1T[:, 0], s.xx1) for x in range(1, 4)], s.s_x1)
src/moonl/proj.py:67:    for sem, sends in ((s.s_mix, 2), (s.s_x1, 3), (s.s_part, 3)):
src/moonl/first.py:27:    exchange.to_die(k, [(x, m.hF[:, SLOT.index(x)], m.hF[:, OWN], s.xf1) for x in range(1, 4)], s.s_f1)
src/moonl/first.py:78:                        (3, m.frecv[:, 2, 0], m.fpart[:, three], s.xp3_3), (3, m.frecv[:, 2, 1], m.fpart[:, two], s.xp3_3)], s.s_f2)
src/moonl/mlp.py:38:        exchange.to_die(k, [(x, m.mrecv[:, x - 1], m.mpart[:, x - 1], (s.xp2_1, s.xp2_2, s.xp2_3)[x - 1])], s.s_mpart)
src/moonl/attn.py:48:    exchange.to_all(k, m.mixR[:], m.mix[:], k.s.xm, k.s.s_mmix, "rearrange", "R (S i) b n -> S (b i) R n", i=16)
src/moonl/oproj.py:51:    exchange.to_die(k, [(x, k.m.h2[:, x], k.m.h2[:, 0], k.s.xx2) for x in range(1, 4)], k.s.s_h2)
src/schedule.py:36:    items += [gate(s.s_x1, 3 * SENT)] + m_loads.out_w(k) + m_loads.gate_up_w(k)
src/schedule.py:40:    items += [gate(s.s_mmix, SENT)] + values
src/schedule.py:41:    items += [gate(s.s_f2, 4 * SENT)] + e_loads.out_w(k)
src/schedule.py:84:    for sem, sends in ((s.s_mpart, 3), (s.s_f1, 3), (s.s_f2, 4), (s.sent, 7)):
src/common/sems.py:14:    "s_mix", "s_x1", "s_part", "s_lat", "s_mmix", "s_h2", "s_mpart", "s_f1", "s_f2",
~~~

The four race lines all name s_h2. The sends in moonl/oproj.py line 51 raise it to 48, and the grep over the whole of src shows no wait on it; line 84 waits for s_mpart, s_f1, s_f2 and sent. Does a wait for s_h2 there order the clear?

The message names the clear of s_h2 by Pool (I-9484), from 48 to 0, not ordered after its three increments (I-2917 to I-2919). These belong to the three to_die sends in moonl/oproj.py line 51, 3 x 16 = 48; the local increment of a send likely lands after Pool has issued it. Before the change, the load list had gate(s.s_h2, 3 * SENT), on which the SP engine waited. The change dropped that gate together with the one on s_f1. s_f1 still has a wait at the end of pool in schedule.py line 84; the grep over src shows none for s_h2. So nothing orders the increments before the clear that follows the layers. Adding s_h2 to line 84 gives it the missing wait.

~~~diff
--- a/src/schedule.py
+++ b/src/schedule.py
@@ -81,7 +81,7 @@
     e_mlp.pool(k)
     m_rows.pool(k)
     m_rows.pool_done(k)
-    for sem, sends in ((s.s_mpart, 3), (s.s_f1, 3), (s.s_f2, 4), (s.sent, 7)):
+    for sem, sends in ((s.s_h2, 3), (s.s_mpart, 3), (s.s_f1, 3), (s.s_f2, 4), (s.sent, 7)):
         nc.gpsimd.wait_ge(sem, sends * SENT)
 def pe(k):
     k.pid_pe = k.nc.tensor.partition_id()
~~~

The check likely passes: Pool then waits for 48 on s_h2 before it ends, so the clear is ordered after the three increments. The wait likely costs almost nothing. A further unordered semaphore is the risk left, though the race lines in check.log named none but s_h2.

~~~text
tile_stack_gte_moonl_ernie.py: 45 modules, 1890 lines
Relative error of output 0 in the simulator: 3.685e-03
Relative error of output 1 in the simulator: 6.470e-03
Relative error of output 2 in the simulator: 8.159e-03
1 passed
~~~

The fix was run again with one part left out at a time (lines of the changed kernel):
- src/schedule.py:84: needed; without it: E   concourse.bass_interp.WorkerRaceCondition: Worker process crashed during simulation: 2 (exit code 1), 3 (exit code 1), 4 (exit code 1), 5 (exit code 1), 6 (exit code 1), 7 (exit code 1), 8 (exit c
- src/schedule.py:160: needed; without it: E   concourse.bass_interp.DeadlockException: Deadlock detected!
- src/schedule.py:161: needed; without it: E   concourse.bass_interp.WorkerRaceCondition: Worker process crashed during simulation: 1 (exit code 1), 2 (exit code 1), 3 (exit code 1), 4 (exit code 1), 5 (exit code 1), 6 (exit code 1), 7 (exit c

## Why

The change's added filler on PE put step 65 of m_mlp.steps inside fill(6) in src/ernie/attn.py, ahead of the transpose. That step waits for hd 7 from dve_up(0), which DVE ran after e_attn.dve, itself waiting at ep 5 for the transpose. The first run printed both waits; with only dve_up(0) moved ahead, the second run got past them.

The first try expected a pass but left out a second fault: the change had dropped the s_h2 gate, and no wait on s_h2 was left in src/. SemaphoreRace named its clear; with s_h2 in Pool's final waits the check passed.

In these kernels, the filler's wait for hd 7 stalled where it preceded the transpose and dve_up(0) stood behind e_attn.dve; it held with the wait later or dve_up(0) earlier.

Read before the verdict: src/schedule.py:1-80, src/schedule.py:80-159, src/schedule.py:159-202, src/moonl/mlp.py:1-80, src/common/mlp.py:1-80, src/common/fill.py:1-30, src/ernie/attn.py:1-76, src/ernie/oproj.py:1-75, src/ernie/qkv.py:1-50, src/moonl/first.py:1-75, src/gte/mlp.py:8-45.
